# Will this change to a Trainium2 kernel pass its check?

The kernel runs 3 model parts in a row (mamba780, stable3, mt5d) on the 8 cores of one Trainium2 chip. It is written with Tile and Bass and kept as a source tree under src/, which a build step joins into one file. The check builds it, runs it in the instruction-level simulator with the race detector on, and compares the outputs with a reference. The source before the change passes.

## The change

~~~diff
--- a/src/mt5d/ffn.py
+++ b/src/mt5d/ffn.py
@@ -17,9 +17,9 @@
     nc.vector.tensor_tensor(out=g1[:], in0=ps[:, 2:, :], in1=roots, op=ALU.mult)
     d["hid"] = kit.sbuf("d.hid", [128, 2, T], BF16)
     nc.vector.scalar_tensor_tensor(out=d["hid"][:], in0=g3[:], scalar=0.5, in1=g1[:], op0=ALU.mult, op1=ALU.mult)
-def send_hidden(kit, d):
+def send_hidden(kit, d, *more):
     d["every"] = kit.sbuf("d.all", [128, 8, 2 * T], BF16)
-    gather(kit, (d["every"][:], d["hid"][:].rearrange("p i t -> p (i t)"), "R p c -> S p R c"))
+    gather(kit, (d["every"][:], d["hid"][:].rearrange("p i t -> p (i t)"), "R p c -> S p R c"), *more)
 def down(kit, d):
     every = d["every"]
     ps = kit.bank(1, "d_down", [T, OUT])
--- a/src/mt5d/memory.py
+++ b/src/mt5d/memory.py
@@ -21,7 +21,7 @@
 def values(kit, d, r):
     if r == 0:
         d["vm"] = kit.sbuf("d.vm", [128, RT, MINE], BF16)
-    ps = kit.bank((3, 6, 7)[r % 3], f"vm_ps{r}", [128, MINE])
+    ps = kit.bank(2 + r % 3, f"vm_ps{r}", [128, MINE])
     over_k(kit, ps[:], [d["memT"][:, k, 128 * r : 128 * r + 128] for k in range(KD)], [d["w_cv"][:, k, :] for k in range(KD)])
     (kit.nc.vector.tensor_copy if r % 2 else kit.nc.scalar.copy)(d["vm"][:, r, :], ps[:])
 
--- a/src/schedule.py
+++ b/src/schedule.py
@@ -63,13 +63,11 @@
     qkv.fresh(kit, s)
     attention(kit, s, d)
     memory.transposed(kit, d)
-    memory.keys(kit, d, 0)
-    warm_bank(kit, 4, 4)
+    warm_bank(kit, 4, 6)
     stable_out.output(kit, s, 0)
     gather(kit, stable_out.send_y(kit, s, 0))
-    memory.keys(kit, d, 1)
-    for r in range(5):
-        memory.values(kit, d, r)
+    for half in range(2):
+        memory.keys(kit, d, half)
 def attention(kit, s, d):
     for name in ("S", "G", "P", "pn", "dg"):
         s[name] = {}
@@ -119,8 +117,9 @@
     selfattn.softmax(kit, d)
     selfattn.mixed(kit, d)
     stream.send_heads(kit, d, "d.all")
-    stable_out.output(kit, s, 1)
-    warm_bank(kit, 2, 10)
+    for r in range(5):
+        memory.values(kit, d, r)
+    warm_bank(kit, 2, 8)
     kit.stream.hold(stream.add_heads(kit, d, d["w_o"]))
     mt5d_loads.outward(kit, d, "co")
     out.store(kit, y0[:, :1536])
@@ -132,8 +131,9 @@
     cross.queries(kit, d)
     warm_bank(kit, 3, 2)
     cross.attend(kit, d)
-    stream.send_heads(kit, d, "d.all2", stable_out.send_y(kit, s, 1))
-    warm_bank(kit, 2, 20)
+    stream.send_heads(kit, d, "d.all2")
+    stable_out.output(kit, s, 1)
+    warm_bank(kit, 2, 4)
     stream.add_heads(kit, d, d["w_co"])
     warm_bank(kit, 2, 4)
     stream.turned(kit, d, stream.copied(kit, d), "g_m")
@@ -142,7 +142,7 @@
     ffn.project(kit, d)
     stream.roots_row(kit, d)
     ffn.hidden(kit, d)
-    ffn.send_hidden(kit, d)
+    ffn.send_hidden(kit, d, stable_out.send_y(kit, s, 1))
     warm_bank(kit, 2, 20)
     ffn.down(kit, d)
     stable_out.store(kit, s, 1)
~~~

## Review

The diff moves memory.values, stable_out.output and stable_out.send_y within src/schedule.py and changes the bank of vm_ps. The first question is which steps now stand before and after each moved call, and which module the name stable_out stands for.

~~~text
$ cat -n src/schedule.py | sed -n '1,80p'
1	from src.common.consts import late_consts
2	from src.common.exchange import gather
3	from src.common.matmul import warm_bank
4	from src.common.types import BF16, ORDERED
5	from src.mamba780 import decay, intake, mix, out, project
6	from src.mt5d import cross, ffn, loads as mt5d_loads, memory, selfattn, stream
7	from src.stable3 import keys, loads, norm, out as stable_out, qkv, scores, values
8	WIDE = (4, 5, 6, 7)
9	def start(kit, m, s):
10	    m.update(intake.load(kit))
11	    intake.load_out(kit, m)
12	    loads.keys(kit, s, 0, 1)
13	    loads.projection(kit, s, "q")
14	    loads.keys(kit, s, 1, 2)
15	def mamba780(kit, m, s, d, y0):
16	    warm_bank(kit, 2, 12)
17	    intake.normed(kit, m)
18	    loads.vectors(kit, s)
19	    mt5d_loads.gains(kit, d)
20	    warm_bank(kit, 6, 4)
21	    intake.steps_row(kit, m)
22	    project.steps(kit, m)
23	    decay.steps(kit, m)
24	    project.gates(kit, m)
25	    intake.taps(kit, m)
26	    project.channels(kit, m, project.LINKS, 2)
27	    project.tapped(kit, m, project.LINKS, 2)
28	    decay.decays(kit, m)
29	    project.gated(kit, m)
30	    decay.fades(kit, m)
31	    project.channels(kit, m, project.VALUES, 3)
32	    intake.scalars(kit, m)
33	    decay.links(kit, m)
34	    project.tapped(kit, m, project.VALUES, 3)
35	    decay.values(kit, m)
36	    mix.mixed(kit, m)
37	    out.gather_mix(kit, m)
38	    late_consts(kit)
39	    qkv.query_places(kit, s)
40	    keys.units(kit, s, 0, 16, banks=WIDE)
41	    step = out.output(kit, m)
42	    kit.stream.hold(step)
43	    loads.keys(kit, s, 2, 4)
44	    out.gather_y(kit, m, y0)
45	    norm.scalars(kit, s)
46	    mt5d_loads.gain_columns(kit, d)
47	    keys.units(kit, s, 16, 32, banks=WIDE)
48	    warm_bank(kit, 5, 12)
49	def stable3(kit, s, d, y0):
50	    kit.stream.hold(norm.normed(kit, s, y0))
51	    for name in "kv":
52	        loads.projection(kit, s, name)
53	    loads.keys(kit, s, 4, 12)
54	    norm.residual(kit, s, y0)
55	    qkv.picks(kit, s)
56	    warm_bank(kit, 5, 3)
57	    qkv.project(kit, s, "q")
58	    qkv.turned(kit, s, "q")
59	    qkv.project(kit, s, "k")
60	    qkv.queries(kit, s)
61	    qkv.turned(kit, s, "k")
62	    qkv.project(kit, s, "v")
63	    qkv.fresh(kit, s)
64	    attention(kit, s, d)
65	    memory.transposed(kit, d)
66	    memory.keys(kit, d, 0)
67	    warm_bank(kit, 4, 4)
68	    stable_out.output(kit, s, 0)
69	    gather(kit, stable_out.send_y(kit, s, 0))
70	    memory.keys(kit, d, 1)
71	    for r in range(5):
72	        memory.values(kit, d, r)
73	def attention(kit, s, d):
74	    for name in ("S", "G", "P", "pn", "dg"):
75	        s[name] = {}
76	    s["mixT"] = kit.sbuf("s.mixT", [80, 4, 96], BF16)
77	    scores.scores(kit, s, 0)
78	    keys.units(kit, s, 32, 36)
79	    loads.values(kit, s, 1)
80	    mt5d_loads.memory(kit, d)
~~~

Line 7 names src/stable3/out.py as stable_out, and lines 63 to 72 show the old order at the end of stable3; the steps after line 80 are not yet shown. Following the second and third hunks, which steps stand around the moved values, output and send_y calls?

~~~text
$ cat -n src/schedule.py | sed -n '80,155p'
80	    mt5d_loads.memory(kit, d)
81	    mt5d_loads.heads(kit, d, "ck", "cv")
82	    scores.softmax(kit, s, 0)
83	    warm_bank(kit, 0, 8)
84	    keys.units(kit, s, 36, 64)
85	    loads.values(kit, s, 0)
86	    values.spread(kit, s, 0)
87	    scores.scores(kit, s, 1)
88	    loads.values(kit, s, 2)
89	    for part in range(2):
90	        loads.out_weights(kit, s, part)
91	    keys.units(kit, s, 64, 68)
92	    scores.softmax(kit, s, 1)
93	    warm_bank(kit, 0, 8)
94	    keys.units(kit, s, 68, 82)
95	    values.spread(kit, s, 1)
96	    keys.units(kit, s, 82, 96)
97	    mt5d_loads.heads(kit, d, "q", "k", "v", "cq")
98	    scores.scores(kit, s, 2)
99	    scores.softmax(kit, s, 2)
100	    for block in range(2):
101	        values.summed(kit, s, block)
102	    values.spread(kit, s, 2)
103	    values.summed(kit, s, 2)
104	    stable_out.gather_mix(kit, s)
105	def mt5d(kit, s, d, y0):
106	    y1 = s["every0"][:].rearrange("p r c -> p (r c)")
107	    stream.turned(kit, d, y1, "g_a")
108	    kit.stream.hold(d["hT_done"])
109	    mt5d_loads.outward(kit, d, "o")
110	    mt5d_loads.hidden(kit, d)
111	    mt5d_loads.down(kit, d)
112	    stream.roots(kit, d, [y1[:, :384], y1[:, 384:]])
113	    warm_bank(kit, 4, 3)
114	    selfattn.project(kit, d)
115	    stream.roots_row(kit, d)
116	    stream.begin(kit, d, y1)
117	    selfattn.scores(kit, d)
118	    warm_bank(kit, 1, 10)
119	    selfattn.softmax(kit, d)
120	    selfattn.mixed(kit, d)
121	    stream.send_heads(kit, d, "d.all")
122	    stable_out.output(kit, s, 1)
123	    warm_bank(kit, 2, 10)
124	    kit.stream.hold(stream.add_heads(kit, d, d["w_o"]))
125	    mt5d_loads.outward(kit, d, "co")
126	    out.store(kit, y0[:, :1536])
127	    stable_out.store(kit, s, 0)
128	    warm_bank(kit, 2, 3)
129	    stream.turned(kit, d, stream.copied(kit, d), "g_c")
130	    stream.roots(kit, d, stream.halves(d))
131	    warm_bank(kit, 3, 3)
132	    cross.queries(kit, d)
133	    warm_bank(kit, 3, 2)
134	    cross.attend(kit, d)
135	    stream.send_heads(kit, d, "d.all2", stable_out.send_y(kit, s, 1))
136	    warm_bank(kit, 2, 20)
137	    stream.add_heads(kit, d, d["w_co"])
138	    warm_bank(kit, 2, 4)
139	    stream.turned(kit, d, stream.copied(kit, d), "g_m")
140	    stream.roots(kit, d, stream.halves(d))
141	    warm_bank(kit, 3, 3)
142	    ffn.project(kit, d)
143	    stream.roots_row(kit, d)
144	    ffn.hidden(kit, d)
145	    ffn.send_hidden(kit, d)
146	    warm_bank(kit, 2, 20)
147	    ffn.down(kit, d)
148	    stable_out.store(kit, s, 1)
149	    ffn.finish(kit, d)
150	def run(kit):
151	    m, s, d = {}, {"raw_k": {}, "raw_v": {}, "kT": {}, "ps": {}, "win": {}}, {"w_down": {}}
152	    with kit.tc.manual_schedule(engines=ORDERED):
153	        start(kit, m, s)
154	        y0 = kit.sbuf("s.y0", [128, 2560], BF16)
155	        mamba780(kit, m, s, d, y0[:, :1536])
~~~

Lines 121 to 148 show the old order; by the diff, values go in after the first send_heads, output part 1 moves after the second, and send_y joins send_hidden. Following stable_out from line 7, which tiles and PSUM banks do output, send_y and store use, and who reads them?

~~~text
$ cat -n src/stable3/out.py | sed -n '1,60p'
1	from src.common.exchange import gather
2	from src.common.matmul import over_k
3	from src.common.types import ALU, BF16
4	from src.stable3.config import NEXT, REST, B, E, H
5	def gather_mix(kit, s):
6	    s["all"] = kit.sbuf("s.all", [E, 8, H, B], BF16)
7	    gather(kit, (s["all"][:].rearrange("e r h b -> e r (h b)"), s["mixT"][:].rearrange("e h b -> e (h b)"), "R p c -> S p R c"))
8	def output(kit, s, part):
9	    name, width, at = (("w_next", NEXT, 0), ("w_rest", REST, NEXT))[part]
10	    every, w = s["all"], s[name]
11	    ps = kit.bank(2 + part, f"y1_ps{part}", [B, width])
12	    last = over_k(kit, ps[:], [every[:, k // H, k % H, :] for k in range(32)], [w[:, k, :] for k in range(32)])
13	    y = s[f"y{part}"] = kit.sbuf(f"s.y{part}_", [B, width], BF16)
14	    kit.nc.vector.tensor_tensor(out=y[:], in0=ps[:], in1=s["res"][:, at : at + width], op=ALU.add)
15	    return last
16	def send_y(kit, s, part):
17	    s[f"every{part}"] = kit.sbuf(f"s.every{part}", [B, 8, (NEXT, REST)[part]], BF16)
18	    return s[f"every{part}"][:], s[f"y{part}"][:], "R p c -> S p R c"
19	def store(kit, s, part):
20	    lo, width = ((0, NEXT), (8 * NEXT, REST))[part]
21	    kit.nc.sync.dma_start(out=kit.outs[1][:, lo : lo + 8 * width], in_=s[f"every{part}"][:].rearrange("p r c -> p (r c)"))
~~~

The diff names the tiles memT, d.vm, w_cv and d.hid, and w_rest of stable3 now lives longer. The question is where each such tile is placed in SBUF, and which plan lines set the offsets of its neighbours.

~~~text
$ grep -rnE 'd\.vm|memT|w_cv|w_out|mixT|every1|s\.y1|d\.hid|d\.all|s\.out' src
src/stable3/values.py:37:    mine = s["mixT"][:, :, PER * i : PER * i + PER].rearrange("e h (q c b) -> e c q b h", q=SIDES, c=LANES)
src/stable3/plan.py:25:    "s.every1": (V2, 3584),
src/stable3/plan.py:38:    "s.mixT": (_A + 11008, 768),
src/stable3/plan.py:41:    "s.y1_": (_A + 12608, 448),
src/stable3/out.py:7:    gather(kit, (s["all"][:].rearrange("e r h b -> e r (h b)"), s["mixT"][:].rearrange("e h b -> e (h b)"), "R p c -> S p R c"))
src/schedule.py:76:    s["mixT"] = kit.sbuf("s.mixT", [80, 4, 96], BF16)
src/schedule.py:90:        loads.out_weights(kit, s, part)
src/schedule.py:109:    mt5d_loads.outward(kit, d, "o")
src/schedule.py:121:    stream.send_heads(kit, d, "d.all")
src/schedule.py:125:    mt5d_loads.outward(kit, d, "co")
src/schedule.py:135:    stream.send_heads(kit, d, "d.all2", stable_out.send_y(kit, s, 1))
src/mt5d/stream.py:56:    d["mixT"] = kit.sbuf("d.mixT", [128, 2, T], BF16)
src/mt5d/stream.py:57:    kit.nc.gpsimd.memset(d["mixT"][64:, 1, :], 0.0)
src/mt5d/stream.py:58:    kit.nc.vector.tensor_copy(d["mixT"][:, 0, :], out[:, 0, :])
src/mt5d/stream.py:59:    kit.nc.scalar.copy(d["mixT"][:64, 1, :], out[:64, 1, :])
src/mt5d/stream.py:62:    gather(kit, (d["every"][:], d["mixT"][:].rearrange("p s t -> p (s t)"), "R p c -> S p R c"), *more)
src/mt5d/plan.py:5:    "d.memT": (KT1 + 20480, 7680),
src/mt5d/plan.py:7:    "d.w_cv": (KT0 + 30464, 2304),
src/mt5d/plan.py:9:    "d.vm": (V2 + 15360, 1920),
src/mt5d/plan.py:28:    "d.mixT": (WIN + 15168, 384),
src/mt5d/plan.py:29:    "d.hid": (WIN + 15552, 384),
src/mt5d/plan.py:34:    "d.all": (ACTS, 3072),
src/mt5d/plan.py:35:    "d.all2": (ACTS + 3072, 3072),
src/mt5d/memory.py:5:    d["memT"] = kit.sbuf("d.memT", [128, KD, SRC], BF16)
src/mt5d/memory.py:10:        (kit.nc.vector.tensor_copy if k % 2 else kit.nc.scalar.copy)(d["memT"][:, k, :], flat[:].rearrange("p r q -> p (r q)"))
src/mt5d/memory.py:17:        over_k(kit, ps[:], [d["w_ck"][:, k, lo : lo + n] for k in range(KD)], [d["memT"][:, k, r0 : r0 + 320] for k in range(KD)])
src/mt5d/memory.py:23:        d["vm"] = kit.sbuf("d.vm", [128, RT, MINE], BF16)
src/mt5d/memory.py:25:    over_k(kit, ps[:], [d["memT"][:, k, 128 * r : 128 * r + 128] for k in range(KD)], [d["w_cv"][:, k, :] for k in range(KD)])
src/mt5d/ffn.py:18:    d["hid"] = kit.sbuf("d.hid", [128, 2, T], BF16)
src/mt5d/ffn.py:21:    d["every"] = kit.sbuf("d.all", [128, 8, 2 * T], BF16)
~~~

Output writes s.y1_ through vector from s.res and bank 3, and send_y names s.every1; the grep pointed to src/mt5d/plan.py lines 5 to 35 for d.memT, d.w_cv, d.vm and d.all. Which tiles share bytes with these, by this plan?

~~~text
$ cat -n src/mt5d/plan.py | sed -n '1,60p'
1	from src.common.plan import ACTS, KT0, KT1, KT2, V0, V1, V2, WIN
2	_A = ACTS + 23328
3	SBUF = {
4	    "d.mem": (KT0 + 20480, 7680),
5	    "d.memT": (KT1 + 20480, 7680),
6	    "d.w_ck": (KT0 + 28160, 2304),
7	    "d.w_cv": (KT0 + 30464, 2304),
8	    "d.kmT": (KT1 + 28160, 3840),
9	    "d.vm": (V2 + 15360, 1920),
10	    "d.w_q": (V2, 2304),
11	    "d.w_k": (V2 + 2304, 2304),
12	    "d.w_v": (V2 + 4608, 2304),
13	    "d.w_cq": (V2 + 6912, 2304),
14	    "d.w_gu": (V2 + 9216, 6144),
15	    "d.w_o": (KT2, 12288),
16	    "d.w_co": (KT2 + 12288, 12288),
17	    "d.w_down": (V0, 3072),
18	    "d.down": (V0 + 3072, 192),
19	    "d.downs": (V0 + 3264, 1536),
20	        "d.xn": (WIN + 3072, 1536),
21	    "d.hT": (WIN + 4608, 1152),
22	    "d.qT": (WIN + 5760, 576),
23	    "d.kT": (WIN + 6336, 576),
24	    "d.v": (WIN + 6912, 384),
25	    "d.s": (WIN + 7296, 1152),
26	    "d.p": (WIN + 8448, 3840),
27	    "d.pT": (WIN + 12288, 2880),
28	    "d.mixT": (WIN + 15168, 384),
29	    "d.hid": (WIN + 15552, 384),
30	    "d.y": (WIN + 15936, 1536),
31	    **{f"d.g{i}": (WIN + 17472 + 768 * i, 768) for i in range(4)},
32	    "d.junk": (WIN + 20544, 768),
33	    "d.R": (WIN + 21312, 384),
34	    "d.all": (ACTS, 3072),
35	    "d.all2": (ACTS + 3072, 3072),
36	    "d.small": (_A, 512),
37	    "d.gain_rows": (ACTS + 19936, 1536),
38	}
~~~

Beyond the mt5d plan, the same grep pointed to src/stable3/plan.py lines 25 to 41 for s.every1, s.mixT and s.y1_. Where do s.all, the w_rest weights, s.res, s.every1 and s.y1_ lie, and which d tiles lie over them?

~~~text
$ cat -n src/stable3/plan.py | sed -n '1,60p'
1	from src.common.plan import ACTS, KT0, KT1, KT2, V0, V1, V2, WIN
2	PIECE = 5120
3	_A = ACTS + 6880
4	SBUF = {
5	    "s.kT0": (KT0, 32768),
6	    "s.kT1": (KT1, 32768),
7	    "s.kT2": (KT2, 32768),
8	    "s.w_q": (KT2, 12800),
9	    "s.w_k": (KT2 + 12800, 12800),
10	    "s.xn": (KT2 + 25600, 3072),
11	    "s.hT": (KT2 + 28672, 3840),
12	    **{f"s.k{i}": (V1 + PIECE * i, PIECE) for i in range(4)},
13	    **{f"s.k{4 + i}": (V0 + PIECE * i, PIECE) for i in range(4)},
14	    **{f"s.k{8 + i}": (V2 + PIECE * i, PIECE) for i in range(4)},
15	    "s.w_v": (V1, 12800),
16	    **{f"s.win{i}": (WIN + 4096 * i, 4096) for i in range(3)},
17	    "s.pm": (WIN + 12288, 4096),
18	    "s.qwin": (WIN + 16512, 7136),
19	    "s.pick": (KT2 + 25600, 3072),
20	    **{f"s.v{i}": (at, 4 * PIECE) for i, at in enumerate((V0, V1, KT1))},
21	    "s.w_next": (KT0, 6144),
22	    "s.w_rest": (KT0 + 6144, 14336),
23	    "s.all": (ACTS, 6144),
24	    "s.y0": (_A, 5120),
25	    "s.every1": (V2, 3584),
26	    "s.q": (_A + 5120, 640),
27	    "s.k": (_A + 5760, 640),
28	    "s.v": (_A + 6400, 640),
29	    "s.knT": (_A + 7040, 768),
30	    "s.vn": (_A + 7808, 480),
31	    "s.turn": (_A + 8288, 768),
32	    "s.raw": (_A + 9056, 512),
33	    "s.p": (_A + 9568, 1024),
34	    "s.diag0": (_A + 8288, 256),
35	    "s.diag1": (ACTS + 17472, 256),
36	    "s.diag2": (ACTS + 23840, 256),
37	    "s.o": (_A + 10848, 160),
38	    "s.mixT": (_A + 11008, 768),
39	    "s.res": (_A + 11776, 640),
40	    "s.y0_": (_A + 12416, 192),
41	    "s.y1_": (_A + 12608, 448),
42	    "s.every0": (_A + 13056, 1536),
43	    "s.rows": (_A + 14592, 1024),
44	    "s.turn_row": (_A + 15616, 64),
45	    "s.small": (_A + 15680, 768),
46	}
~~~

The plans put s.all at ACTS for 6144 bytes, d.all at ACTS and d.all2 at ACTS plus 3072, 3072 each; s.every1 shares V2 with d.w_q and d.w_k. As line 122 already reads s.all after send_heads, which tile does send_heads in src/mt5d/stream.py (grep line 62) write, and with which banks?

~~~text
$ cat -n src/mt5d/stream.py | sed -n '1,80p'
1	from src.common import norms
2	from src.common.exchange import gather
3	from src.common.matmul import over_k, transposes
4	from src.common.types import ALU, BF16, F32
5	from src.mt5d.config import EPS, KD, PAIRS, D, T
6	HALF = D // 2
7	def small(kit, name, width, at, dtype=F32):
8	    return kit.sbuf("d.small", [128, width], dtype, part=at)
9	def begin(kit, d, x):
10	    d["x"] = kit.bank(6, "d_stream", [T, 2, 512])[:, :, :HALF]
11	    for i in range(2):
12	        kit.nc.tensor.matmul(d["x"][:, i, :], lhsT=kit.consts.ident[:T, :T], rhs=x[:, HALF * i : HALF * i + HALF], start=True, stop=True)
13	def halves(d):
14	    return [d["x"][:, i, :] for i in range(2)]
15	def turned(kit, d, x, gain):
16	    nc = kit.nc
17	    d["hT"] = kit.sbuf("d.hT", [128, KD, T], BF16)
18	    flat = kit.bank(0, "d_x_t", [128, KD, 128], BF16)
19	    cols = x.rearrange("t (p k) -> t k p", k=KD)
20	    d["hT_done"] = transposes(kit, flat[:, :, :], [cols[:, k, :] for k in range(KD)], kit.consts.ident)
21	    for k0, k1 in ((0, 3), (3, KD)):
22	        scale = d[gain][:, k0:k1].unsqueeze(2).to_broadcast([128, k1 - k0, T])
23	        nc.vector.tensor_tensor(out=d["hT"][:, k0:k1, :], in0=flat[:, k0:k1, :T], in1=scale, op=ALU.mult)
24	def roots(kit, d, parts):
25	    ms, rs = small(kit, "ms", 2, 96)[:T, :], small(kit, "rs", 1, 128)[:T, :]
26	    junk = kit.sbuf("d.junk", [T, HALF], BF16)
27	    norms.mean_square_act(kit, parts, junk[:], [ms[:, 0:1], ms[:, 1:2]], D)
28	    norms.inverse_root(kit, rs, ms[:, 0:1], EPS, ms[:, 1:2])
29	    d["rs"] = rs
30	def roots_row(kit, d):
31	    ps = kit.bank(5, "d_roots", [128, T])
32	    d["R"] = kit.sbuf("d.R", [128, T], F32)
33	    kit.nc.tensor.matmul(ps[:], lhsT=d["rs"].to_broadcast([T, 128]), rhs=kit.consts.ident32[:T, :T], start=True, stop=True)
34	    kit.nc.scalar.copy(d["R"][:], ps[:])
35	def copied(kit, d):
36	    x = kit.sbuf("d.xn", [T, D], BF16)
37	    for i, part in enumerate(halves(d)):
38	        kit.nc.vector.tensor_copy(x[:, HALF * i : HALF * i + HALF], part)
39	    return x[:]
40	def head_rows(h):
41	    return slice(64 * (h % 2), 64 * (h % 2) + 64), h // 2
42	def across(kit, bank, w, right, width):
43	    ps = kit.bank(bank, f"across{bank}", [128, 2, width])
44	    for slot, (lo, n) in enumerate(((0, 128), (128, 64))):
45	        over_k(kit, ps[:n, slot, :], [w[:, k, lo : lo + n] for k in range(KD)], right)
46	    return ps
47	def split(kit, out, ps, scale=None):
48	    nc, width = kit.nc, ps.shape[2]
49	    if scale is None:
50	        nc.vector.tensor_copy(out[:, 0::2, :], ps[:64, :, :])
51	        nc.scalar.copy(out[:, 1, :], ps[64:, 0, :])
52	    else:
53	        nc.vector.tensor_tensor(out=out[:, 0::2, :], in0=ps[:64, :, :], in1=scale[:64, :].unsqueeze(1).to_broadcast([64, 2, width]), op=ALU.mult)
54	        nc.vector.tensor_tensor(out=out[:, 1, :], in0=ps[64:, 0, :], in1=scale[64:, :], op=ALU.mult)
55	def take(kit, d, out):
56	    d["mixT"] = kit.sbuf("d.mixT", [128, 2, T], BF16)
57	    kit.nc.gpsimd.memset(d["mixT"][64:, 1, :], 0.0)
58	    kit.nc.vector.tensor_copy(d["mixT"][:, 0, :], out[:, 0, :])
59	    kit.nc.scalar.copy(d["mixT"][:64, 1, :], out[:64, 1, :])
60	def send_heads(kit, d, place, *more):
61	    d["every"] = kit.sbuf(place, [128, 8, 2 * T], BF16)
62	    gather(kit, (d["every"][:], d["mixT"][:].rearrange("p s t -> p (s t)"), "R p c -> S p R c"), *more)
63	def add_heads(kit, d, w):
64	    every = d["every"]
65	    left = [every[:, 2 * i, :T] for i in range(PAIRS)] + [every[:64, 2 * i, T:] for i in range(PAIRS)]
66	    for half, out in enumerate(halves(d)):
67	        cols = slice(HALF * half, HALF * half + HALF)
68	        step = over_k(kit, out, left, [w[:, 0, i, cols] for i in range(PAIRS)] + [w[:64, 1, i, cols] for i in range(PAIRS)], first=False)
69	    return step
~~~

Both plans import ACTS from src/common/plan.py, and every tile is taken through kit.sbuf or kit.bank. The question is where these are defined and how a new tile at occupied bytes or a taken bank is made to wait or is refused.

~~~text
$ grep -rnE 'def (sbuf|bank|hold|after|gather|warm_bank|over_k|_)|ACTS|release|tile_pool|\.bank\(|SBUF|ORDERED' src/common
src/common/section.py:2:    def __init__(self, kit, name):
src/common/section.py:9:    def __init__(self, kit):
src/common/kit.py:6:    def __init__(self, tc, ins, outs, stack, plans):
src/common/kit.py:12:    def sbuf(self, name, shape, dtype, part=0):
src/common/kit.py:14:    def bank(self, number, name, shape, *dtype):
src/common/kit.py:15:        return self.arena.bank(number, name, shape, *dtype)
src/common/arena.py:4:SBUF_BYTES = 212_800
src/common/arena.py:6:    def __init__(self, tc, stack, *plans):
src/common/arena.py:11:                assert at % 32 == 0 and at + size <= SBUF_BYTES, (name, at, size)
src/common/arena.py:13:        self.bytes = stack.enter_context(tc.tile_pool(name="arena", bufs=1))
src/common/arena.py:14:        self.banks = stack.enter_context(tc.tile_pool(name="banks", bufs=1, space=PSUM))
src/common/arena.py:15:    def sbuf(self, name, shape, dtype, part=0):
src/common/arena.py:20:    def bank(self, number, name, shape, dtype=F32):
src/common/stream.py:4:    def __init__(self, kit):
src/common/stream.py:9:    def hold(self, step):
src/common/order.py:3:def after(kit, later, earlier, reason):
src/common/consts.py:4:    def __init__(self, kit):
src/common/plan.py:2:WIN, V0, V1, V2, ACTS, END = 102400, 127168, 147648, 168128, 188608, 212800
src/common/plan.py:3:SBUF = {
src/common/matmul.py:1:def over_k(kit, out, left, right, first=True, last=True):
src/common/matmul.py:17:def warm_bank(kit, bank, times):
src/common/matmul.py:18:    warm(kit, kit.bank(bank, "heat", [128, 4, 128])[:], times)
src/common/exchange.py:2:def gather(kit, *sends):
src/common/types.py:9:ORDERED = {_ENGINE.PE, _ENGINE.Activation, _ENGINE.DVE, _ENGINE.SP, _ENGINE.Pool}
~~~

Line 61 takes place d.all or d.all2 and line 62 gathers into it; the grep pointed to src/common/arena.py, exchange.py and kit.py, and printed one ACTS value, 188608. How does arena turn plan offsets into tiles, and what happens when two names overlap?

~~~text
$ cat -n src/common/arena.py | sed -n '1,40p'
1	from math import prod
2	from src.common.types import F32, PSUM, SIZE
3	BANK = 2048
4	SBUF_BYTES = 212_800
5	class Arena:
6	    def __init__(self, tc, stack, *plans):
7	        self.plan = {}
8	        for plan in plans:
9	            for name, (at, size) in plan.items():
10	                assert name not in self.plan, name
11	                assert at % 32 == 0 and at + size <= SBUF_BYTES, (name, at, size)
12	                self.plan[name] = (at, size)
13	        self.bytes = stack.enter_context(tc.tile_pool(name="arena", bufs=1))
14	        self.banks = stack.enter_context(tc.tile_pool(name="banks", bufs=1, space=PSUM))
15	    def sbuf(self, name, shape, dtype, part=0):
16	        at, size = self.plan[name]
17	        need = prod(shape[1:]) * SIZE[dtype]
18	        assert part + need <= size, (name, part, need, size)
19	        return self.bytes.tile(list(shape), dtype, name=name.replace(".", "_"), offset=at + part)
20	    def bank(self, number, name, shape, dtype=F32):
21	        assert prod(shape[1:]) * SIZE[dtype] <= BANK * (8 - number), (name, shape)
22	        return self.banks.tile(list(shape), dtype, name=name, offset=number * BANK)
~~~

The line 62 gather and the changed send_hidden both pass their sends, three values each, into gather in src/common/exchange.py, found by the grep there. How many receive buffers and semaphores does a gather with one or two sends use, and does it wait on them?

~~~text
$ cat -n src/common/exchange.py | sed -n '1,60p'
1	ALL = [list(range(8))]
2	def gather(kit, *sends):
3	    with kit.tc.collective(replica_groups=ALL, shared_outs=[every for every, _, _ in sends], sems=len(sends)) as link:
4	        due = [link.remote_dma_broadcast_einops(every, mine, remote_sem=came, repeat=how) for came, (every, mine, how) in zip(link.sems, sends)]
5	        for came, inc, (every, _, _) in zip(link.sems, due, sends):
6	            link.wait_inc(came, inc, acquire=[every])
~~~

Arena line 19 passes a fixed offset and keeps no live list; gather acquires each receive tile at wait_inc. Open: s.all against d.all and d.all2, s.every1 at V2, vm_ps in banks 2 to 4. When does the library let a new tile take bytes whose old tile is read later in program order?

~~~text
$ grep -rnE '(last|final) (use|read|access)|overlap.*(release|tile|wait)|release.*(after|last|wait|overlap)|shared_outs' docs
(library or docs, not printed)
~~~

The grep pointed to docs/trainium-docs/programming-models/02-tile.md line 48: offset tiles may overlap and a first write waits for overlapping tiles written earlier, cut before it says for which users. Does that wait include reads of the old tile traced after the new tile's first write, as output part 1 reads s.all?

~~~text
$ cat -n docs/trainium-docs/programming-models/02-tile.md | sed -n '44,94p'
(library or docs, not printed)
~~~

02-tile.md line 48 answers yes: a first write waits for the last use of tiles written earlier on its bytes. By the change PE runs add_heads (line 124), which needs d.all, before output part 1, which d.all waits for. The s.every1 bytes V2 to V2+3584 meet d.w_q and d.w_k; the users of those weights, and of banks 2 to 4, were not all read, so they stay open. Does the changed kernel stop in this cycle?

## Verdict

1. The change moves stable_out.output part 1 from src/schedule.py line 122, ahead of add_heads at line 124, to after the second send_heads (line 135). Its matmuls read s.all (src/stable3/out.py lines 10 to 12).
2. s.all covers ACTS to ACTS+6144 (src/stable3/plan.py line 23). d.all covers ACTS to ACTS+3072 and d.all2 ACTS+3072 to ACTS+6144 (src/mt5d/plan.py lines 34 and 35). Arena places each at its fixed offset, and the Tile page says that a first write waits for the last use of earlier tiles there.
3. Before, the gather into d.all (src/mt5d/stream.py lines 60 to 62) waited for output part 1. That stood ahead of add_heads on PE, so PE could finish it, and d.all could then arrive.
4. Now the gather into d.all waits for output part 1. On PE that follows add_heads, whose matmuls read d.all (stream.py lines 63 to 68). PE is in ORDERED (src/common/types.py line 9), and run uses manual_schedule, so the order stands. The cycle is: d.all arrival, add_heads, output part 1, d.all arrival. The d.all2 gather closes no gap.
5. Open: banks 2 to 4 for vm_ps, s.every1 on the d.w_q and d.w_k bytes, and the two-send gather, which takes one semaphore per send (exchange.py line 3). These weigh less. d.vm starts at V2+15360, where d.w_gu ends (9216+6144), and w_rest ends at KT0+20480, where d.mem starts.
6. The cycle weighs most, and the outcome is a deadlock, likely found by the build.

Forecast: deadlock.

## The check

~~~text
tile_stack_mamba780_stable3_mt5d.py: 39 modules, 1342 lines
E   concourse.bass_interp.DeadlockException: Deadlock detected!
E   Tile d_all_2398 (needed by I-2399, InstRemoteDMABroadcastHostgenTriggerAnt from src/common/exchange.py:3) is waiting for a slot of tag 'offset=188608 bytes=3072 bufs=1 align_bytes=32' of pool 'arena' (bufs=1); live tiles on the bytes of that tag's free slots: s_all_2142.
E   If tiles on the same bytes must be live at the same time, give one of them other bytes, for example with offset= or a larger ring window.
Core 0 deadlocked waiting for tile slot d_all_2398 (space=SB, bytes=393216, tag=Some("offset=188608 bytes=3072 bufs=1 align_bytes=32_arena_95")) in I-2399
(cores stuck: [0]; every core's waits and its program are in check.log)
1 failed
~~~

## Finding the cause

The output answers the question: the build stops, since d_all_2398 at offset 188608 waits for the live tile s_all_2142. One cure that keeps output part 1 late would give d.all and d.all2 other bytes. Which plan entries in src/ lie in the KT1 region, where src/stable3/plan.py line 20 puts s.v2, and in the ACTS region?

~~~text
$ grep -rnE 'KT1|ACTS|\(_A|_A =' src
src/stable3/plan.py:1:from src.common.plan import ACTS, KT0, KT1, KT2, V0, V1, V2, WIN
src/stable3/plan.py:3:_A = ACTS + 6880
src/stable3/plan.py:6:    "s.kT1": (KT1, 32768),
src/stable3/plan.py:20:    **{f"s.v{i}": (at, 4 * PIECE) for i, at in enumerate((V0, V1, KT1))},
src/stable3/plan.py:23:    "s.all": (ACTS, 6144),
src/stable3/plan.py:24:    "s.y0": (_A, 5120),
src/stable3/plan.py:26:    "s.q": (_A + 5120, 640),
src/stable3/plan.py:27:    "s.k": (_A + 5760, 640),
src/stable3/plan.py:28:    "s.v": (_A + 6400, 640),
src/stable3/plan.py:29:    "s.knT": (_A + 7040, 768),
src/stable3/plan.py:30:    "s.vn": (_A + 7808, 480),
src/stable3/plan.py:31:    "s.turn": (_A + 8288, 768),
src/stable3/plan.py:32:    "s.raw": (_A + 9056, 512),
src/stable3/plan.py:33:    "s.p": (_A + 9568, 1024),
src/stable3/plan.py:34:    "s.diag0": (_A + 8288, 256),
src/stable3/plan.py:35:    "s.diag1": (ACTS + 17472, 256),
src/stable3/plan.py:36:    "s.diag2": (ACTS + 23840, 256),
src/stable3/plan.py:37:    "s.o": (_A + 10848, 160),
src/stable3/plan.py:38:    "s.mixT": (_A + 11008, 768),
src/stable3/plan.py:39:    "s.res": (_A + 11776, 640),
src/stable3/plan.py:40:    "s.y0_": (_A + 12416, 192),
src/stable3/plan.py:41:    "s.y1_": (_A + 12608, 448),
src/stable3/plan.py:42:    "s.every0": (_A + 13056, 1536),
src/stable3/plan.py:43:    "s.rows": (_A + 14592, 1024),
src/stable3/plan.py:44:    "s.turn_row": (_A + 15616, 64),
src/stable3/plan.py:45:    "s.small": (_A + 15680, 768),
src/mamba780/plan.py:1:from src.common.plan import ACTS, KT0, KT1, V2
src/mamba780/plan.py:2:_B = KT1 + 9216
src/mamba780/plan.py:10:    "m.u2": (KT1, 1280),
src/mamba780/plan.py:11:    "m.gate2": (KT1 + 1280, 1536),
src/mamba780/plan.py:12:    "m.vdt": (KT1 + 2816, 768),
src/mamba780/plan.py:13:    "m.w_dt": (KT1 + 3584, 160),
src/mamba780/plan.py:14:    "m.taps": (KT1 + 3744, 1280),
src/mamba780/plan.py:15:    "m.u": (KT1 + 5024, 1312),
src/mamba780/plan.py:16:    "m.skips": (KT1 + 6336, 768),
src/mamba780/plan.py:17:    "m.g_rows": (KT1 + 7104, 256),
src/mamba780/plan.py:18:    "m.row": (KT1 + 7360, 32),
src/mamba780/plan.py:19:    "m.skip": (KT1 + 7392, 32),
src/mamba780/plan.py:31:    "m.all": (ACTS, 6176),
src/mamba780/plan.py:32:    "m.small": (ACTS + 6176, 704),
(50 lines in all)
~~~

The output names the tile wait but no PSUM bank. Output part 1 takes bank 3 (src/stable3/out.py line 11) at its new place, and vm_ps takes banks 2 to 4. Which other bank calls in src/ name these banks?

~~~text
$ grep -rnE 'kit\.bank\(|across\(kit' src
src/stable3/norm.py:9:    flat = kit.bank(5, "affine_t", [128, RUN, 2 * KD // RUN], BF16)
src/stable3/norm.py:14:    turn = kit.bank(4, "turn_ps", [128, 2, TURN])
src/stable3/norm.py:39:        flats.append(kit.bank(third, f"s_x_t{third}", [128, RUN, 128], BF16))
src/stable3/values.py:9:        wide = kit.bank(quarter % 2, f"spread_ps{i}{quarter}", [128, 4, 128])
src/stable3/values.py:19:    out = kit.bank(5, f"o_ps{i}", [128, SIDES, E])
src/stable3/values.py:35:    flat = kit.bank(4, f"o_t{i}", [E, 1, 128], BF16)
src/stable3/scores.py:9:    out = s["S"][i] = kit.bank(2, f"s_ps{i}", [128, STEPS, H * CHUNKS])
src/stable3/scores.py:10:    gram = s["G"][i] = kit.bank(4, f"gram_ps{i}", [128, 128])
src/stable3/qkv.py:13:    ps = s["ps"][name] = kit.bank({"q": 3, "k": 4, "v": 6}[name], f"{name}_ps", [B, H, E])
src/stable3/qkv.py:27:    qT = kit.bank(0, "q_t", [E, H, B], BF16)
src/stable3/qkv.py:37:    kT = kit.bank(1, "kn_t", [E, H, B], BF16)
src/stable3/qkv.py:42:    vn = kit.bank(5, "vn_ps", [128, BLOCKS, E])
src/stable3/out.py:11:    ps = kit.bank(2 + part, f"y1_ps{part}", [B, width])
src/stable3/keys.py:14:    ring = [kit.bank(bank, f"k_t{first}_{bank}", [128, UNIT, 128]) for bank in banks[: last - first]]
src/mamba780/mix.py:5:    out = kit.bank(1, "mix_ps", [128, 3, 128])
src/mamba780/mix.py:15:    total = kit.bank(0, "ss_ps", [128, 1])
src/mamba780/intake.py:36:    wide = kit.bank(5, "row_ps", [128, 2 * H])
src/mamba780/intake.py:45:    flat = kit.bank(4, "taps_t", [128, 5, TAPS], BF16)
src/mamba780/intake.py:56:    flat = kit.bank(5, "gain_t", [128, 1, 4], BF16)
src/mamba780/intake.py:60:    wide = kit.bank(4, "skip_ps", [128, 3])
src/mamba780/intake.py:78:        flat = kit.bank(half, f"x_t{half}", [128, 6, 128], BF16)
src/mamba780/decay.py:19:    run_ps = kit.bank(5, "run_ps", [128, H])
src/mamba780/decay.py:23:    wide = kit.bank(4, "run_wide", [128, H, 128])
src/mamba780/decay.py:36:    base = kit.bank(2, "link_ps", [128, 128])
src/mamba780/decay.py:42:    flat = kit.bank(3, "val_t", [128, 3, 128], BF16)
src/mamba780/project.py:8:    m["dt_ps"] = kit.bank(5, "dt_ps", [128, 6])
src/mamba780/project.py:11:    u = kit.bank(bank, f"u_ps{bank}", [128, len(tiles), 128])
src/mamba780/project.py:17:    out = kit.bank(bank, f"tap_ps{bank}", [128, len(tiles), 128])
src/mamba780/project.py:25:    z = m["z_ps"] = kit.bank(0, "z_ps", [128, 3, 128])
src/mamba780/out.py:14:    y_ps = kit.bank(3, "y_ps", [128, OUT])
src/common/matmul.py:18:    warm(kit, kit.bank(bank, "heat", [128, 4, 128])[:], times)
src/mt5d/selfattn.py:9:    q_ps = across(kit, 1, d["w_q"], right, T)
src/mt5d/selfattn.py:12:    k_ps = across(kit, 2, d["w_k"], right, T)
src/mt5d/selfattn.py:14:    v_ps = d["v_ps"] = kit.bank(3, "d_v", [T, MINE])
src/mt5d/selfattn.py:21:    s_ps = d["s_ps"] = kit.bank(4, "d_s", [T, H, T])
src/mt5d/selfattn.py:40:    flat = kit.bank(5, "d_p_t", [T, H, T], BF16)
src/mt5d/selfattn.py:44:    out = kit.bank(1, "d_mix", [128, 2, T])
src/mt5d/cross.py:9:    split(kit, d["qT"], across(kit, 1, d["w_cq"], [d["hT"][:, k, :] for k in range(KD)], T))
src/mt5d/cross.py:11:    s = d["cs"][h] = kit.bank(2 + 2 * (h % 2), f"d_cs{h}", [T, SRC])
src/mt5d/cross.py:26:    flat = kit.bank(0, f"d_cp_t{h}", [128, RT, 128], BF16)
(52 lines in all)
~~~

The KT1 bytes below KT1+20480 are candidates for d.all and d.all2, if s.kT1, s.v2 and the mamba tiles there are no longer read by then. Which lines of src/stable3/values.py read the v tiles, and is the last such read ahead of send_heads at line 119 of the changed schedule?

~~~text
$ cat -n src/stable3/values.py | sed -n '1,60p'
1	from src.common.section import close
2	from src.common.types import ALU, BF16, F32
3	from src.stable3.config import GROUPS, PER, STEPS, E, H
4	SIDES, LANES = 2, 4
5	def spread(kit, s, i):
6	    nc = kit.nc
7	    win = s["win"][i] = kit.sbuf(f"s.win{i}", [128, LANES, STEPS, 32], BF16)
8	    for quarter in range(4):
9	        wide = kit.bank(quarter % 2, f"spread_ps{i}{quarter}", [128, 4, 128])
10	        lo = 4 * quarter
11	        for j in range(4):
12	            weights = s["P"][i][:, lo + j, :, :].rearrange("p b c -> p (b c)")
13	            nc.tensor.matmul(wide[:, j, :], lhsT=weights, rhs=kit.consts.ident[:], start=True, stop=True)
14	        for q in range(SIDES):
15	            part = wide[:, :, 64 * q : 64 * q + 64].rearrange("p j (c n) -> p c j n", c=LANES)
16	            (nc.scalar.copy if quarter % 2 else nc.vector.tensor_copy)(win[:, :, lo : lo + 4, 16 * q : 16 * q + 16], part)
17	def summed(kit, s, i):
18	    nc, win, raw = kit.nc, s["win"][i], s["raw_v"][i]
19	    out = kit.bank(5, f"o_ps{i}", [128, SIDES, E])
20	    summed, done = kit.sections.count("summed"), {}
21	    with kit.sections.open("values", done):
22	        fresh = s["vn"][:, i, :].unsqueeze(1).to_broadcast([128, SIDES, E])
23	        nc.tensor.matmul(out[:], lhsT=s["dg"][i][:].rearrange("p c q b h -> p (c q b h)"), rhs=fresh, start=True, stop=False)
24	        for j in range(STEPS):
25	            for c in range(LANES):
26	                step = nc.tensor.matmul(
27	                    out[32 * c : 32 * c + 32, :, :], lhsT=win[:, c, j, :], rhs=raw[:, c:GROUPS:LANES, E * j : E * j + E], start=False, stop=j == STEPS - 1
28	                )
29	        summed.tick(step)
30	        close(done, (summed, [out, win, s["dg"][i], s["vn"], raw]))
31	    half, o = kit.sbuf("s.raw", [128, E], F32), kit.sbuf("s.o", [128, E], BF16)
32	    side = kit.consts.side
33	    nc.vector.tensor_scalar(out=half[:], in0=out[:, 0, :], scalar1=side[:, 0:1], scalar2=None, op0=ALU.mult)
34	    nc.vector.scalar_tensor_tensor(out=o[:], in0=out[:, 1, :], scalar=side[:, 1:2], in1=half[:], op0=ALU.mult, op1=ALU.add)
35	    flat = kit.bank(4, f"o_t{i}", [E, 1, 128], BF16)
36	    nc.tensor.transpose(flat[:, 0, :], o[:], kit.consts.ident[:])
37	    mine = s["mixT"][:, :, PER * i : PER * i + PER].rearrange("e h (q c b) -> e c q b h", q=SIDES, c=LANES)
38	    rows = flat[:, 0, :].rearrange("e (c q b h) -> e c q b h", c=LANES, q=SIDES, b=4)
39	    for q in range(SIDES):
40	        (nc.scalar.copy if q else nc.vector.tensor_copy)(mine[:, :, q], rows[:, :, q])
~~~

The change also puts output part 1 between the second send_heads and add_heads, after cross.attend in src/schedule.py. Which banks and tiles does src/mt5d/cross.py use, and are d.vm and banks 2 to 4 read there before output part 1 writes bank 3?

~~~text
$ cat -n src/mt5d/cross.py | sed -n '1,60p'
1	from src.common import softmax
2	from src.common.matmul import over_k, transposes
3	from src.common.types import ALU, BF16
4	from src.mt5d.config import H, KD, RT, SCALE, SRC, E, T
5	from src.mt5d.stream import across, head_rows, small, split, take
6	WIDE = 512
7	def queries(kit, d):
8	    d["qT"] = kit.sbuf("d.qT", [E, H, T], BF16)
9	    split(kit, d["qT"], across(kit, 1, d["w_cq"], [d["hT"][:, k, :] for k in range(KD)], T))
10	def scores(kit, d, h):
11	    s = d["cs"][h] = kit.bank(2 + 2 * (h % 2), f"d_cs{h}", [T, SRC])
12	    for lo, hi in ((0, WIDE), (WIDE, SRC)):
13	        kit.nc.tensor.matmul(s[:, lo:hi], lhsT=d["qT"][:, h, :], rhs=d["kmT"][:, h, lo:hi], start=True, stop=True)
14	def tops(kit, d, h):
15	    nc = kit.nc
16	    var = d["var"][h] = small(kit, f"cross{h}", 4, 224 + 32 * h)[:T, :]
17	    softmax.tops(kit, var[:, 0:1], d["cs"][h][:])
18	    nc.vector.scalar_tensor_tensor(out=var[:, 0:1], in0=var[:, 0:1], scalar=-1.0, in1=d["rs8"], op0=ALU.mult, op1=ALU.mult)
19	def exponents(kit, d, h):
20	    p = d["cp"][h] = kit.sbuf("d.p", [T, SRC], BF16, part=2 * SRC * h)
21	    var = d["var"][h]
22	    softmax.exponents(kit, p[:], d["cs"][h][:], d["rs8"], var[:, 0:1], var[:, 1:2])
23	def weights(kit, d, h):
24	    nc, p = kit.nc, d["cp"][h]
25	    softmax.shares(kit, p[:], d["var"][h][:, 1:2])
26	    flat = kit.bank(0, f"d_cp_t{h}", [128, RT, 128], BF16)
27	    transposes(kit, flat[:, :, :], [p[:, 128 * r : 128 * r + 128] for r in range(RT)], kit.consts.ident)
28	    pT = kit.sbuf("d.pT", [128, RT, T], BF16, part=2 * RT * T * h)
29	    nc.vector.tensor_copy(pT[:], flat[:, :, :T])
30	    rows, slot = head_rows(h)
31	    over_k(kit, d["cmix"][rows, slot, :], [d["vm"][:, r, E * h : E * h + E] for r in range(RT)], [pT[:, r, :] for r in range(RT)])
32	def attend(kit, d):
33	    d["cs"], d["cp"], d["var"] = {}, {}, {}
34	    d["rs8"] = small(kit, "rs8", 1, 320)[:T, :]
35	    kit.nc.vector.tensor_single_scalar(out=d["rs8"], in_=d["rs"], scalar=SCALE, op=ALU.mult)
36	    for h in range(2):
37	        scores(kit, d, h)
38	    for h in range(2):
39	        tops(kit, d, h)
40	        exponents(kit, d, h)
41	    scores(kit, d, 2)
42	    d["cmix"] = kit.bank(1, "d_cmix", [128, 2, T])
43	    weights(kit, d, 0)
44	    tops(kit, d, 2)
45	    exponents(kit, d, 2)
46	    weights(kit, d, 1)
47	    weights(kit, d, 2)
48	    take(kit, d, d["cmix"])
~~~

No bank entry printed for the steps after attend blocks output part 1: it takes bank 3, and the scores in cross.py feed weights and take before it. Entries at KT1 to KT1+6144 in the printed plans are s.kT1, s.v2 and mamba tiles; values.py reads v tiles in summed, called ahead of mt5d. The grep cut ten lines, so a further entry is likely absent but unseen. Do d.all and d.all2 at KT1 end the cycle?

The message says that d_all_2398 at offset 188608, needed by the gather in src/common/exchange.py line 3, waits for the live tile s_all_2142. s.all lies at ACTS for 6144 bytes (src/stable3/plan.py line 23), and d.all and d.all2 lie inside it (src/mt5d/plan.py lines 34 and 35). The change moved stable_out.output part 1, the last reader of s.all, behind add_heads and the second send_heads in src/schedule.py. PE takes its steps in order: add_heads needs the gathered d.all, d.all waits for output part 1, and output part 1 stands behind add_heads. The moved line stable_out.output(kit, s, 1) set this off. Other bytes for both receive tiles let s.all live on and keep the new order.

~~~diff
--- a/src/mt5d/plan.py
+++ b/src/mt5d/plan.py
@@ -31,8 +31,8 @@
     **{f"d.g{i}": (WIN + 17472 + 768 * i, 768) for i in range(4)},
     "d.junk": (WIN + 20544, 768),
     "d.R": (WIN + 21312, 384),
-    "d.all": (ACTS, 3072),
-    "d.all2": (ACTS + 3072, 3072),
+    "d.all": (KT1, 3072),
+    "d.all2": (KT1 + 3072, 3072),
     "d.small": (_A, 512),
     "d.gain_rows": (ACTS + 19936, 1536),
 }
~~~

The build likely orders the kernel, because the gathers into d.all and d.all2 no longer wait for s.all. The check likely passes, with output part 1 still behind the second send_heads and values still under the first.

~~~text
tile_stack_mamba780_stable3_mt5d.py: 39 modules, 1342 lines
Relative error of output 0 in the simulator: 3.911e-03
Relative error of output 1 in the simulator: 4.927e-03
Relative error of output 2 in the simulator: 7.617e-03
1 passed
~~~

## Why

The plans put d.all (ACTS, 3072 bytes) inside s.all (ACTS, 6144 bytes). The change moved stable_out.output part 1, which reads s.all, behind the first add_heads in src/schedule.py. That add_heads reads d.all, the gather into d.all waited for s.all to be free, and output part 1 stood later in the PE order: a cycle. Tile's scheduler refused the build, naming d_all_2398 as waiting and s_all_2142 as live. With d.all and d.all2 moved together to KT1 and the new order kept, the check passed; the runs do not separate the two moves.

With d.all on bytes of s.all, the kernel passed when output part 1 preceded the first add_heads and deadlocked when it followed; with both receive tiles on other bytes, the later order passed.

Read before the verdict: src/schedule.py:1-80, src/schedule.py:80-155, src/stable3/out.py:1-60, src/mt5d/plan.py:1-60, src/stable3/plan.py:1-60, src/mt5d/stream.py:1-80, src/common/arena.py:1-40, src/common/exchange.py:1-60, docs/trainium-docs/programming-models/02-tile.md:44-94.
